# Will this change to a Trainium2 kernel pass its check?

The kernel runs 3 model parts in a row (granite350, mixerl, yuan) on the 8 cores of one Trainium2 chip. It is written with Tile and Bass and kept as a source tree under src/, which a build step joins into one file. The check builds it, runs it in the instruction-level simulator with the race detector on, and compares the outputs with a reference. The source before the change passes.

## The change

~~~diff
--- a/src/order.py
+++ b/src/order.py
@@ -1,26 +1,25 @@
 ORDER = [
-  ("consts",), ("squares", 0),  ("idle", 8), ("turn", 0), ("scales", 0), ("squares", 1), ("prepare",), ("scales", 1),  ("idle", 12), ("turn", 1), ("project", 0), ("project", 1),
-   ("others",), ("squares", 2), ("split", 0), ("split", 1), ("squares", 4), ("peak", 0, 0), ("turn", 2), ("turn", 3), ("scales", 2), ("row", 0),
-  ("project", 2), ("weights", 0), ("peak", 1, 0), ("squares", 3), ("scales", 3), ("row", 1), ("split", 2), ("norm", 0), ("scales", 4),
-  ("project", 3), ("turn", 4), ("mix", 0), ("weights", 1), ("peak", 2, 0), ("norm", 1), ("peak", 2, 1), ("squares", 6), ("squares", 5),
-  ("split", 3), ("send", 0), ("project", 4), ("row", 2), ("scales", 6), ("scales", 5), ("peak", 3, 0), ("mix", 1), ("weights", 2), ("peak", 3, 1),
-  ("split", 4), ("norm", 2), ("turn", 5), ("clear", 0), ("resid", 0), ("turn", 6), ("row", 3), ("mix", 2), ("send", 1),  ("rturn", 0), ("project", 5),
-  ("peak", 4, 0), ("weights", 3), ("send", 2), ("squares", 7), ("split", 5), ("norm", 3), ("peak", 4, 1), ("clear", 1), ("resid", 1), ("peak", 4, 2),
-   ("idle", 7), ("rturn", 1),  ("idle", 7), ("gate", 0), ("peak", 4, 3), ("turn", 7), ("project", 6), ("scales", 7), ("hturn", 0), ("mix", 3), ("send", 3), ("row", 4),
-  ("clear", 2), ("resid", 2),  ("down", 0), ("peak", 5, 0), ("project", 7), ("split", 6), ("peak", 5, 1), ("rturn", 2), ("gate", 1), ("peak", 5, 2),
-  ("weights", 4), ("norm", 4), ("peak", 5, 3), ("hturn", 1), ("resid", 3), ("mix", 4), ("row", 5),  ("idle", 6), ("gate", 2), ("send", 4), ("peak", 6, 0),
-  ("split", 7), ("down", 1), ("peak", 6, 1), ("hturn", 2), ("rturn", 3), ("peak", 6, 2), ("add", 0), ("fold", 0), ("down", 2), ("peak", 6, 3),
-  ("weights", 5), ("row", 6), ("resid", 4), ("peak", 7, 0), ("norm", 5), ("add", 1), ("peak", 7, 1), ("add", 2), ("peak", 7, 2), ("fold", 1),
-  ("mix", 5), ("peak", 7, 3), ("fold", 2),  ("idle", 5), ("weights", 6), ("mstat", 0, 1), ("row", 7), ("mstat", 0, 0), ("send", 5), ("mstat", 0, 2), ("norm", 6),
-  ("resid", 5), ("rturn", 4), ("mix", 6), ("mvec",), ("weights", 7), ("home", 0), ("mcenter", 0), ("mscale", 0), ("norm", 7), ("fold", 3), ("mup",), ("mix", 7),
-  ("gate", 3), ("mdn", 0), ("fold", 4), ("mdn", 1), ("mstat", 1, 0), ("send", 6), ("send", 7), ("hturn", 3), ("mdn", 2), ("mstat", 1, 1),
-  ("mstat", 1, 2), ("down", 3), ("gate", 4), ("rturn", 5), ("hturn", 4), ("mcenter", 1), ("mscale", 1),  ("idle", 24), ("add", 3), ("mout",), ("fold", 5),
-  ("down", 4), ("resid", 6), ("gate", 5), ("fold", 6), ("resid", 7), ("fold", 7), ("rturn", 6), ("mcup", 0), ("mcup", 1), ("mcup", 3), ("hturn", 5),
-  ("mcup", 2), ("mcdn", 0), ("mbias",), ("add", 4), ("rturn", 7), ("mcdn", 1), ("gate", 6), ("mcdn", 2),  ("idle", 6), ("madd", 0), ("down", 5), ("mhand", 0),
-   ("idle", 9), ("madd", 1),  ("idle", 6), ("hturn", 6), ("mhand", 1), ("down", 6),  ("idle", 7), ("gate", 7), ("hturn", 7), ("madd", 2), ("down", 7), ("add", 5), ("add", 6), ("add", 7), ("home", 1), ("show", 0),
-  ("yscale", 0), ("ygate", 0, 0), ("yhid", 0, 0), ("yscale", 1), ("ygate", 0, 1), ("yhid", 0, 1), ("ygate", 1, 1), ("yturn", 0),
-  ("ygate", 1, 0), ("yhid", 1, 0), ("yhid", 1, 1), ("ydn", 0, 0), ("yturn", 1), ("ydn", 0, 1), ("ydn", 1, 0), ("yadd", 0, 0), 
-  ("ydn", 1, 1), ("show", 1), ("yadd", 1, 0), ("yadd", 0, 1),  ("idle", 12), ("yadd", 1, 1),
- ("show", 2),
+    ("consts",), ("squares", 0), ("scales", 0), ("prepare",), ("idle", 8), ("turn", 0), ("squares", 1), ("idle", 6), ("turn", 1), ("project", 0), ("squares", 2), ("scales", 1),
+    ("project", 1), ("split", 0), ("others",), ("turn", 2), ("squares", 3), ("split", 1), ("scales", 2), ("peak", 0, 0), ("row", 0), ("squares", 4),
+    ("project", 2), ("peak", 1, 0), ("scales", 4), ("weights", 0), ("norm", 0), ("row", 1), ("split", 2), ("mix", 0), ("weights", 1), ("send", 0),
+    ("norm", 1), ("mix", 1), ("peak", 2, 0), ("turn", 3), ("squares", 7), ("scales", 3), ("peak", 2, 1), ("squares", 5), ("turn", 4), ("row", 2),
+    ("project", 3), ("resid", 0), ("split", 3), ("send", 1), ("rturn", 0), ("project", 4), ("scales", 5), ("peak", 3, 0), ("weights", 2), ("turn", 5),
+    ("peak", 3, 1), ("split", 4), ("norm", 2), ("resid", 1), ("squares", 6), ("scales", 7), ("mix", 2), ("project", 5), ("row", 3), ("gate", 0),
+    ("send", 2), ("peak", 4, 0), ("turn", 6), ("weights", 3), ("rturn", 1), ("peak", 4, 1), ("hturn", 0), ("split", 5), ("scales", 6), ("project", 6),
+    ("norm", 3), ("peak", 4, 2), ("down", 0), ("mix", 3), ("peak", 4, 3), ("resid", 2), ("row", 4), ("rturn", 2), ("gate", 1), ("peak", 5, 0),
+    ("split", 6), ("weights", 4), ("hturn", 1), ("send", 3), ("norm", 4), ("peak", 5, 1), ("clear", 0), ("turn", 7), ("peak", 5, 2), ("down", 1),
+    ("peak", 5, 3), ("row", 5), ("gate", 2), ("peak", 6, 0), ("add", 0), ("fold", 0), ("peak", 6, 1), ("hturn", 2), ("mstat", 0, 0), ("mix", 4),
+    ("down", 2), ("peak", 6, 2), ("add", 1), ("project", 7), ("send", 4), ("fold", 1), ("peak", 6, 3), ("weights", 5), ("norm", 5), ("row", 6),
+    ("split", 7), ("resid", 3), ("mix", 5), ("peak", 7, 0), ("add", 2), ("peak", 7, 1), ("mstat", 0, 1), ("send", 5), ("fold", 2), ("rturn", 3),
+    ("mstat", 0, 2), ("peak", 7, 2), ("weights", 6), ("norm", 6), ("peak", 7, 3), ("fold", 3), ("row", 7), ("mix", 6), ("clear", 1), ("mvec",),
+    ("mcenter", 0), ("mscale", 0), ("send", 6), ("weights", 7), ("norm", 7), ("fold", 4), ("mup",), ("mix", 7), ("resid", 4), ("gate", 3), ("mdn", 0),
+    ("mdn", 1), ("mstat", 1, 0), ("mdn", 2), ("mstat", 1, 1), ("mstat", 1, 2), ("fold", 5), ("hturn", 3), ("rturn", 4), ("down", 3), ("mcenter", 1),
+    ("mscale", 1), ("home", 0), ("resid", 5), ("mout",), ("gate", 4), ("clear", 2), ("fold", 6), ("send", 7), ("hturn", 4), ("rturn", 5),
+    ("resid", 6), ("add", 3), ("down", 4), ("fold", 7), ("rturn", 6), ("mcup", 1), ("mcup", 3), ("mcup", 2), ("resid", 7), ("mcup", 0), ("rturn", 7),
+    ("mcdn", 0), ("add", 4), ("mcdn", 1), ("gate", 5), ("mcdn", 2), ("hturn", 5), ("mbias",), ("madd", 0), ("gate", 6), ("madd", 1), ("mhand", 0),
+    ("mhand", 1), ("down", 5), ("madd", 2), ("hturn", 6), ("gate", 7), ("down", 6), ("ygate", 0, 0), ("yscale", 0), ("yhid", 0, 0), ("hturn", 7),
+    ("down", 7), ("yscale", 1), ("ygate", 0, 1), ("yhid", 0, 1), ("add", 5), ("add", 6), ("yturn", 0), ("add", 7), ("home", 1), ("show", 0),
+    ("ydn", 0, 0), ("ydn", 0, 1), ("ygate", 1, 0), ("ygate", 1, 1), ("yhid", 1, 0), ("yhid", 1, 1), ("yadd", 0, 0), ("yturn", 1), ("yadd", 0, 1),
+    ("ydn", 1, 0), ("ydn", 1, 1), ("show", 1), ("yadd", 1, 0), ("yadd", 1, 1), ("show", 2),
 ]
 
~~~

## Review

The diff replaces the whole ORDER list in src/order.py, moving steps such as clear, home, send and scales. Which files and lines in src/ read ORDER, and where are its step names turned into calls?

~~~text
$ grep -rnE 'ORDER|"(clear|home|send|scales|squares|others|idle|prepare|show|mhand|mvec|resid|consts)"|def (clear|home|send|scales|squares|others|idle|prepare|show|mhand|mvec|resid|consts)' src
src/outputs.py:4:def send(k, g, at, left):
src/outputs.py:13:def show(k, g, at, left):
src/schedule.py:7:    "consts": consts.emit, "idle": group.idle, "clear": consts.clear, "prepare": prepare.fold, "others": prepare.others, "squares": scales.squares, "scales": scales.scales, "turn": front.turn, "project": front.project, "split": front.split,
src/schedule.py:8:    "peak": attend.peak, "row": attend.row, "weights": attend.weights, "norm": attend.norm, "mix": attend.mix, "send": output.send_mix,
src/schedule.py:9:    "resid": output.residual, "rturn": output.turn, "gate": ffn.gate, "hturn": ffn.turn, "down": ffn.down, "add": granite_finish.add, "home": outputs.send, "show": outputs.show,
src/schedule.py:10:    "mvec": mixer_prepare.spread, "mstat": norm.stats, "mcenter": norm.center, "mscale": norm.scale, "mup": tokens.up, "mdn": tokens.down,
src/schedule.py:12:    "mhand": mixer_finish.hand_over,
src/schedule.py:22:    for what, *args in order.ORDER:
src/common/arena.py:35:    ("consts", CONSTS, None), ("granite_w", GRANITE_W, None), ("mixer_w", MIXER_W, None), ("yuan_w", YUAN_W, None), ("kept", KEPT, None),
src/common/home.py:6:def send(k, sends):
src/common/consts.py:27:def clear(k, i, at, left):
src/common/pe.py:14:def idle(k, n, at, left):
src/common/pe.py:15:    left["idle"] = n
src/common/pe.py:18:    for _ in range(left.pop("idle", 0)):
src/order.py:1:ORDER = [
src/order.py:2:  ("consts",), ("squares", 0),  ("idle", 8), ("turn", 0), ("scales", 0), ("squares", 1), ("prepare",), ("scales", 1),  ("idle", 12), ("turn", 1), ("project", 0), ("project", 1),
src/order.py:3:   ("others",), ("squares", 2), ("split", 0), ("split", 1), ("squares", 4), ("peak", 0, 0), ("turn", 2), ("turn", 3), ("scales", 2), ("row", 0),
src/order.py:4:  ("project", 2), ("weights", 0), ("peak", 1, 0), ("squares", 3), ("scales", 3), ("row", 1), ("split", 2), ("norm", 0), ("scales", 4),
src/order.py:5:  ("project", 3), ("turn", 4), ("mix", 0), ("weights", 1), ("peak", 2, 0), ("norm", 1), ("peak", 2, 1), ("squares", 6), ("squares", 5),
src/order.py:6:  ("split", 3), ("send", 0), ("project", 4), ("row", 2), ("scales", 6), ("scales", 5), ("peak", 3, 0), ("mix", 1), ("weights", 2), ("peak", 3, 1),
src/order.py:7:  ("split", 4), ("norm", 2), ("turn", 5), ("clear", 0), ("resid", 0), ("turn", 6), ("row", 3), ("mix", 2), ("send", 1),  ("rturn", 0), ("project", 5),
src/order.py:8:  ("peak", 4, 0), ("weights", 3), ("send", 2), ("squares", 7), ("split", 5), ("norm", 3), ("peak", 4, 1), ("clear", 1), ("resid", 1), ("peak", 4, 2),
src/order.py:9:   ("idle", 7), ("rturn", 1),  ("idle", 7), ("gate", 0), ("peak", 4, 3), ("turn", 7), ("project", 6), ("scales", 7), ("hturn", 0), ("mix", 3), ("send", 3), ("row", 4),
src/order.py:10:  ("clear", 2), ("resid", 2),  ("down", 0), ("peak", 5, 0), ("project", 7), ("split", 6), ("peak", 5, 1), ("rturn", 2), ("gate", 1), ("peak", 5, 2),
src/order.py:11:  ("weights", 4), ("norm", 4), ("peak", 5, 3), ("hturn", 1), ("resid", 3), ("mix", 4), ("row", 5),  ("idle", 6), ("gate", 2), ("send", 4), ("peak", 6, 0),
src/order.py:13:  ("weights", 5), ("row", 6), ("resid", 4), ("peak", 7, 0), ("norm", 5), ("add", 1), ("peak", 7, 1), ("add", 2), ("peak", 7, 2), ("fold", 1),
src/order.py:14:  ("mix", 5), ("peak", 7, 3), ("fold", 2),  ("idle", 5), ("weights", 6), ("mstat", 0, 1), ("row", 7), ("mstat", 0, 0), ("send", 5), ("mstat", 0, 2), ("norm", 6),
src/order.py:15:  ("resid", 5), ("rturn", 4), ("mix", 6), ("mvec",), ("weights", 7), ("home", 0), ("mcenter", 0), ("mscale", 0), ("norm", 7), ("fold", 3), ("mup",), ("mix", 7),
src/order.py:16:  ("gate", 3), ("mdn", 0), ("fold", 4), ("mdn", 1), ("mstat", 1, 0), ("send", 6), ("send", 7), ("hturn", 3), ("mdn", 2), ("mstat", 1, 1),
src/order.py:17:  ("mstat", 1, 2), ("down", 3), ("gate", 4), ("rturn", 5), ("hturn", 4), ("mcenter", 1), ("mscale", 1),  ("idle", 24), ("add", 3), ("mout",), ("fold", 5),
src/order.py:18:  ("down", 4), ("resid", 6), ("gate", 5), ("fold", 6), ("resid", 7), ("fold", 7), ("rturn", 6), ("mcup", 0), ("mcup", 1), ("mcup", 3), ("hturn", 5),
src/order.py:19:  ("mcup", 2), ("mcdn", 0), ("mbias",), ("add", 4), ("rturn", 7), ("mcdn", 1), ("gate", 6), ("mcdn", 2),  ("idle", 6), ("madd", 0), ("down", 5), ("mhand", 0),
src/order.py:20:   ("idle", 9), ("madd", 1),  ("idle", 6), ("hturn", 6), ("mhand", 1), ("down", 6),  ("idle", 7), ("gate", 7), ("hturn", 7), ("madd", 2), ("down", 7), ("add", 5), ("add", 6), ("add", 7), ("home", 1), ("show", 0),
src/order.py:23:  ("ydn", 1, 1), ("show", 1), ("yadd", 1, 0), ("yadd", 0, 1),  ("idle", 12), ("yadd", 1, 1),
src/order.py:24: ("show", 2),
src/granite350/output.py:5:def send_mix(k, t, at, left):
src/granite350/output.py:12:def residual(k, t, at, left):
src/granite350/prepare.py:22:def others(k, at, left):
src/granite350/scales.py:4:def squares(k, t, at, left):
src/granite350/scales.py:10:    left["squares", t] = left["junk"] = (k.act, act + 1)
(43 lines in all)
~~~

ORDER is read at src/schedule.py:22; clear is src/common/consts.py:27 and home is outputs.send, which shares a name with src/common/home.py:6. The diff moves all three clear steps later. Which memory does clear write, on which engine, and what does it wait for?

~~~text
$ cat -n src/common/consts.py | sed -n '1,60p'
1	from src.common.isa import A
2	FAR = -(2.0**100)
3	def emit(k, at, left):
4	    nc, t = k.nc, k.t
5	    pe, act, dve, pool = at
6	    nc.vector.memset(t.ones[:], 1.0).then_inc(k.dve, 1)
7	    nc.gpsimd.memset(t.blank[:], 0.0).then_inc(k.pool, 1)
8	    nc.vector.memset(t.neg[:], FAR).then_inc(k.dve, 1)
9	    nc.vector.wait_ge(k.dve, dve + 1)
10	    nc.vector.tensor_copy(t.onesb[:], t.ones[:]).then_inc(k.dve, 1)
11	    nc.vector.wait_ge(k.dve, dve + 2)
12	    nc.vector.tensor_copy(t.negb[:], t.neg[:]).then_inc(k.dve, 1)
13	    nc.vector.memset(t.half[:], -0.5).then_inc(k.dve, 1)
14	    nc.gpsimd.wait_ge(k.dve, dve + 3)
15	    nc.gpsimd.affine_select(out=t.ident[:], in_=t.onesb[:], pattern=[[-1, 128]], compare_op=A.is_equal, fill=0.0, base=0, channel_multiplier=1).then_inc(k.pool, 1)
16	    nc.gpsimd.wait_ge(k.dve, dve + 5)
17	    nc.gpsimd.affine_select(out=t.mask[:], in_=t.negb[:], pattern=[[1, 128]], compare_op=A.is_gt, fill=0.0, base=0, channel_multiplier=-1).then_inc(k.pool, 1)
18	    for h in range(2):
19	        nc.gpsimd.affine_select(out=t.mask_t[:, h], in_=t.negb[:], pattern=[[-1, 128]], compare_op=A.is_gt, fill=0.0, base=0, channel_multiplier=1).then_inc(k.pool, 1)
20	    nc.vector.memset(t.g_k[64:128, :], 0.0).then_inc(k.dve, 1)
21	    nc.vector.memset(t.g_q[64:128], 0.0).then_inc(k.dve, 1)
22	    nc.vector.wait_ge(k.dve, dve + 6)
23	    nc.vector.memset(t.g_k[64:65, :], 1.0).then_inc(k.dve, 1)
24	    nc.vector.memset(t.g_v[:, :, 64:65], 1.0).then_inc(k.dve, 1)
25	    left["ident"], left["masks"], left["operands"] = (k.pool, pool + 2), (k.pool, pool + 5), (k.dve, dve + 9)
26	    return pe, act, dve + 9, pool + 5
27	def clear(k, i, at, left):
28	    k.nc.gpsimd.memset((k.t.g_yall0, k.t.g_yall1, k.t.m_yall)[i][:], 0.0).then_inc(k.pool, 1)
29	    k.nc.gpsimd.wait_ge(k.pool, at[3] + 1)
30	    return at[0], at[1], at[2], at[3] + 1
~~~

The grep placed the loop over ORDER at src/schedule.py:22 but did not show how a step gets its waits. How does the loop pass the at and left arguments, and what does it do around each step of the diff's list?

~~~text
$ cat -n src/schedule.py | sed -n '1,60p'
1	from src import order, outputs
2	from src.common import consts, pe as group, stream
3	from src.granite350 import attend, ffn, finish as granite_finish, front, output, plan as granite_plan, prepare, scales
4	from src.mixerl import channels, finish as mixer_finish, norm, plan as mixer_plan, prepare as mixer_prepare, tokens
5	from src.yuan import down, fold, gate, plan as yuan_plan
6	STEPS = {
7	    "consts": consts.emit, "idle": group.idle, "clear": consts.clear, "prepare": prepare.fold, "others": prepare.others, "squares": scales.squares, "scales": scales.scales, "turn": front.turn, "project": front.project, "split": front.split,
8	    "peak": attend.peak, "row": attend.row, "weights": attend.weights, "norm": attend.norm, "mix": attend.mix, "send": output.send_mix,
9	    "resid": output.residual, "rturn": output.turn, "gate": ffn.gate, "hturn": ffn.turn, "down": ffn.down, "add": granite_finish.add, "home": outputs.send, "show": outputs.show,
10	    "mvec": mixer_prepare.spread, "mstat": norm.stats, "mcenter": norm.center, "mscale": norm.scale, "mup": tokens.up, "mdn": tokens.down,
11	    "mout": channels.hand_out, "mbias": channels.add_bias, "mcup": channels.up, "mcdn": channels.down, "madd": mixer_finish.add,
12	    "mhand": mixer_finish.hand_over,
13	    "fold": fold.fold, "yscale": gate.scales, "ygate": gate.gate, "yhid": gate.hidden, "yturn": gate.turn, "ydn": down.down, "yadd": down.add,
14	}
15	def run(k):
16	    for load in granite_plan.loads(k):
17	        stream.issue(k, load)
18	    stream.trickle(k, mixer_plan.loads(k) + yuan_plan.loads(k))
19	    left = {("bank", b): (k.pe, 0) for b in range(8)}
20	    left["junk"], left["rotation"] = (k.act, 0), (k.dve, 0)
21	    at = (0, 0, 0, 0)
22	    for what, *args in order.ORDER:
23	        at = STEPS[what](k, *args, at, left)
~~~

The clear lines show a gpsimd memset of g_yall0, g_yall1 or m_yall with no wait ahead, and the loop adds none. In the diff clear 2 now follows home 0. Where are these three tiles, their home and their readers or remote writers named in src/?

~~~text
$ grep -rnE 'yall|zeroed|cleared|home|g_ysum|m_ysum' src
src/outputs.py:1:from src.common import home
src/outputs.py:7:        home.send(k, [(left["y0", OUT[0][1] - 1], m.g_yall0, flat(m.g_y[:, OUT[0][0] : OUT[0][1]]), k.y0_in[0])])
src/outputs.py:11:        home.send(k, [(last[0], m.g_yall1, flat(m.g_y[:, a:b]), k.y0_in[1]), (last[1], m.m_yall, flat(m.m_y[:]), k.y1_in)])
src/outputs.py:16:        home.landed(k, [(k.y0_in[0], 1)], 0)
src/outputs.py:17:        inc(k.shown["g_yall0"], 1)
src/outputs.py:19:        home.landed(k, [(k.y0_in[1], 1), (k.y1_in, 1)], 3)
src/outputs.py:20:        inc(k.shown["g_yall1"], 1)
src/outputs.py:21:        inc(k.shown["m_yall"], 1)
src/outputs.py:25:            inc(k.shown[f"y_yall{i}"], 1)
src/outputs.py:29:    for out, (a, b), slots in ((outs[0], OUT[0], m.g_yall0), (outs[0], OUT[1], m.g_yall1), (outs[1], (0, 3), m.m_yall)):
src/outputs.py:31:    for i, slots in enumerate((m.y_yall0, m.y_yall1)):
src/schedule.py:9:    "resid": output.residual, "rturn": output.turn, "gate": ffn.gate, "hturn": ffn.turn, "down": ffn.down, "add": granite_finish.add, "home": outputs.send, "show": outputs.show,
src/common/kit.py:16:    k.shown = {n: tc.alloc_semaphore(f"shown {n}", fresh=True) for n in ("g_yall0", "g_yall1", "m_yall", "y_yall0", "y_yall1")}
src/common/arena.py:11:    "m_bs": ((2, 3, 6), F32), "m_bg": ((2, 8, 18), F32), "g_yall0": ((8, 384), BF), "g_yall1": ((8, 640), BF), "m_yall": ((8, 384), BF),
src/common/arena.py:33:YUAN_OUT = {"y_y": ((2, 2, 128), BF), "y_yall0": ((2, 8, 128), BF), "y_yall1": ((2, 8, 128), BF)}
src/common/home.py:10:        home = get_cc_xor_peer_info(arm.logical, rank)
src/common/home.py:11:        assert home.peer_dma_mask.bit_count() == ENGINES[rank]
src/common/home.py:14:            g.remote_dma(slots[:, rank], block, landed, k.posted, home.peer_pid, home.peer_routing_id, home.peer_dma_mask)
src/common/consts.py:28:    k.nc.gpsimd.memset((k.t.g_yall0, k.t.g_yall1, k.t.m_yall)[i][:], 0.0).then_inc(k.pool, 1)
src/order.py:15:  ("resid", 5), ("rturn", 4), ("mix", 6), ("mvec",), ("weights", 7), ("home", 0), ("mcenter", 0), ("mscale", 0), ("norm", 7), ("fold", 3), ("mup",), ("mix", 7),
src/order.py:20:   ("idle", 9), ("madd", 1),  ("idle", 6), ("hturn", 6), ("mhand", 1), ("down", 6),  ("idle", 7), ("gate", 7), ("hturn", 7), ("madd", 2), ("down", 7), ("add", 5), ("add", 6), ("add", 7), ("home", 1), ("show", 0),
src/build.py:88:            home, new = load(self.modules[n.value.id]).resolve(n.attr, at)
src/build.py:90:            top and self.strong.add(home)
src/build.py:94:                home, new = self.resolve(n.id, at)
src/build.py:96:                top and self.strong.add(home)
src/yuan/down.py:23:    exchange.gather(k, (m.y_yall0, m.y_yall1)[i][:, h], m.y_y[:, i, h], k.y2_in[i])
~~~

The grep for step names also found a table of regions at src/common/arena.py:35, with consts and weights as entries. Where is memory placed for the tiles that clear writes, and which entries share bytes?

~~~text
$ cat -n src/common/arena.py | sed -n '1,70p'
1	from types import SimpleNamespace
2	from src.common.isa import BANK, BF, F32, P
3	CONSTS = {
4	    "ident": ((128,), BF), "mask": ((128,), BF), "mask_t": ((2, 128), BF), "ones": ((128,), F32), "neg": ((128,), F32),
5	    "onesb": ((128,), BF), "negb": ((128,), BF), "half": ((8,), F32), "blank": ((512,), BF), "rows": ((128,), BF), "cols": ((28,), F32),
6	}
7	GRANITE_W = {"g_wo": ((8, 128), BF), "g_wgu": ((8, 512), BF), "g_wd": ((2, 1024), BF)}
8	MIXER_W = {"m_wtu": ((3, 512), BF), "m_wtd": ((4, 384), BF), "m_wup": ((8, 512), BF), "m_wdn": ((4, 1024), BF), "m_row": ((5, 128), BF), "m_vec": ((5, 128), BF)}
9	YUAN_W = {"y_w": ((8, 1376), BF), "y_wd": ((6, 2048), BF), "y_stage": ((2, 1376), BF), "y_fold": ((2, 688), F32)}
10	KEPT = {
11	    "m_bs": ((2, 3, 6), F32), "m_bg": ((2, 8, 18), F32), "g_yall0": ((8, 384), BF), "g_yall1": ((8, 640), BF), "m_yall": ((8, 384), BF),
12	    "g_y": ((8, 128), BF), "m_y": ((3, 128), BF), "part": ((3, 1024), BF), "parts": ((3, 8, 128), BF),
13	}
14	GRANITE_FRONT = {
15	    "g_x": ((8, 1024), BF), "g_wqkv": ((8, 256), BF), "g_gain": ((8,), BF), "g_ga": ((8,), F32), "g_cs": ((8, 3, 32), BF),     "g_rstd": ((8,), F32), "g_junk": ((1024,), BF), "g_xt": ((2, 8, 128), BF), "g_ss": ((8,), F32), "g_csr": ((2, 3, 32), F32), "g_t1": ((3, 2, 32), F32), "g_t2": ((3, 2, 32), F32),
16	    "g_qk": ((2, 192), BF), "g_q": ((8, 2, 128), BF), "g_k": ((1024,), BF), "g_v": ((8, 66), BF), "g_nmx": ((2, 2), F32),
17	    "g_nm": ((2,), BF), "g_p": ((8, 2, 128), BF), "g_rs": ((2,), F32), "g_mixn": ((128,), BF),
18	}
19	GRANITE_FFN = {
20	    "g_xs": ((8, 128), BF), "g_mix": ((8, 128), BF), "g_mixg": ((3, 8, 128), BF), "g_x1n": ((8, 128), F32), "g_x1b": ((2, 128), BF),
21	    "g_junk1": ((8, 128), BF), "g_x1": ((8, 65), F32), "g_x1g": ((3, 8, 65), F32), "g_hr": ((8,), F32), "g_cc": ((8,), F32),
22	    "g_th": ((256,), F32), "g_tmp": ((256,), F32), "g_hid": ((256,), BF), "g_hidt": ((2, 128), BF),
23	}
24	MIXER = {
25	    "m_mv": ((3, 2), F32), "m_rs": ((3,), F32), "m_h": ((3, 128), F32), "m_hb": ((3, 128), BF),
26	    "m_u": ((4, 128), BF), "m_x2": ((3, 128), F32), "m_h2t": ((384,), BF), "m_h2g": ((8, 384), BF), "m_hid": ((4, 384), BF),
27	    "m_junk": ((2, 128), BF), "y_t": ((130,), F32), "y_g": ((8, 130), F32),
28	}
29	YUAN = {
30	    "y_hr": ((2,), F32), "y_cc": ((2,), F32), "y_th": ((2, 688), F32), "y_tmp": ((2, 688), F32), "y_hid": ((2, 688), BF),
31	    "y_hidt": ((2, 6, 128), BF),
32	}
33	YUAN_OUT = {"y_y": ((2, 2, 128), BF), "y_yall0": ((2, 8, 128), BF), "y_yall1": ((2, 8, 128), BF)}
34	LAYOUT = [
35	    ("consts", CONSTS, None), ("granite_w", GRANITE_W, None), ("mixer_w", MIXER_W, None), ("yuan_w", YUAN_W, None), ("kept", KEPT, None),
36	    ("front", GRANITE_FRONT, None), ("ffn", GRANITE_FFN, None), ("mixer", MIXER, "front"), ("yuan", {**MIXER, **YUAN}, "front"), ("yuan_out", YUAN_OUT, "ffn"),
37	]
38	SIZE = {BF: 2, F32: 4}
39	FRONT, PEAKS, WEIGHTS, MIXED, GATE = (0, 1), 2, (3, 4), 5, (6, 7)
40	HIDDEN, MIXED_UP = (0, 1, 2, 3), (4, 5)
41	def bytes_of(shape, dtype):
42	    n = SIZE[dtype]
43	    for d in shape:
44	        n *= d
45	    return (n + 31) // 32 * 32
46	def offsets():
47	    base, end, out = {}, 0, {}
48	    for region, tensors, on in LAYOUT:
49	        at = base[region] = end if on is None else base[on]
50	        for name, (shape, dtype) in tensors.items():
51	            out[name] = at
52	            at += bytes_of(shape, dtype)
53	        end = max(end, at)
54	    return out, end
55	def slab_of(nc):
56	    return nc.sbuf_tensor("slab", [P, offsets()[1] // 4], F32)
57	def open_slab(nc):
58	    table, size = offsets()
59	    start = nc.sbuf_base - size
60	    assert start % 32 == 0
61	    return SimpleNamespace(
62	        **{name: nc.alloc_sbuf_tensor_at(name, [P, *shape], dtype, offset=start + table[name])
63	           for _, tensors, _ in LAYOUT for name, (shape, dtype) in tensors.items()})
64	def open_banks(nc):
65	    return [nc.alloc_psum_tensor(f"bank{i}", [P, BANK], F32) for i in range(8)]
~~~

Arena places the g_yall tiles and m_yall in kept, shared with nothing, while MIXER and YUAN overlay front; the remote writes to g_yall0, g_yall1 and m_yall are home.send lines in src/outputs.py. Where are remote sends, exchanges and gathers made, and which landed counts are waited for in src/?

~~~text
$ grep -rnE 'exchange\.|remote_dma|landed|prior|parts\.|\.posted' src
src/main.py:17:            nc.gpsimd.wait_ge(k.sent, 39 * exchange.PIECE)
src/main.py:18:            nc.gpsimd.wait_ge(k.told, 22 * exchange.CREDIT)
src/outputs.py:16:        home.landed(k, [(k.y0_in[0], 1)], 0)
src/outputs.py:19:        home.landed(k, [(k.y0_in[1], 1), (k.y1_in, 1)], 3)
src/common/parts.py:9:        nc.vector.wait_ge(k.parts_ok[s], exchange.CREDIT * (q // SLOTS))
src/common/parts.py:10:        nc.scalar.wait_ge(k.parts_ok[s], exchange.CREDIT * (q // SLOTS))
src/common/parts.py:18:    exchange.scatter(k, k.t.parts[:, s], k.t.part[:, s], k.parts_in[s])
src/common/parts.py:24:    nc.tensor.wait_ge(k.parts_in[s], exchange.PIECE * (q // SLOTS + 1))
src/common/parts.py:31:        exchange.credit(k, k.parts_ok[q % SLOTS])
src/common/kit.py:8:    k.sent, k.told, k.posted = (nc.alloc_semaphore(n) for n in ("sent", "told", "posted"))
src/common/home.py:12:        for ready, slots, block, landed in sends:
src/common/home.py:14:            g.remote_dma(slots[:, rank], block, landed, k.posted, home.peer_pid, home.peer_routing_id, home.peer_dma_mask)
src/common/home.py:15:def landed(k, waits, posts):
src/common/home.py:22:            g.wait_ge(k.posted, posts * ENGINES[rank])
src/common/rms.py:9:def scale(k, at, sums, out, eps, landed):
src/common/rms.py:12:    nc.vector.wait_ge(*landed)
src/common/rms.py:16:def gate_scales(k, at, sums, half_r, scale_u, eps, landed):
src/common/rms.py:17:    pe, act, dve, pool = scale(k, at, sums, half_r, 4 * eps, landed)
src/common/exchange.py:2:def gather(k, out, mine, landed, pattern="R p f -> S p R f", **sizes):
src/common/exchange.py:3:    sent = k.nc.gpsimd.remote_dma_broadcast_einops(out, mine, remote_sem=landed, local_sem=k.sent, repeat=pattern, sizes=sizes or None)
src/common/exchange.py:5:def scatter(k, out, mine, landed):
src/common/exchange.py:6:    sent = k.nc.gpsimd.remote_dma_broadcast_einops(out, mine, remote_sem=landed, local_sem=k.sent, rearrange="R p (S f) -> S p R f")
src/granite350/output.py:9:        nc.gpsimd.wait_ge(k.mix_ok[s], exchange.CREDIT * (t // SLOTS))
src/granite350/output.py:10:    exchange.gather(k, m.g_mixg[:, s], m.g_mix[:, t], k.mix_in[s])
src/granite350/output.py:19:    nc.tensor.wait_ge(k.mix_in[s], exchange.PIECE * (t // SLOTS + 1))
src/granite350/output.py:46:        nc.gpsimd.wait_ge(k.x1_ok[s], exchange.CREDIT * (t // SLOTS))
src/granite350/output.py:47:    exchange.gather(k, m.g_x1g[:, s], m.g_x1[:, t], k.x1_in[s])
src/granite350/output.py:50:        exchange.credit(k, k.mix_ok[s])
src/granite350/finish.py:7:    pe, act, dve, pool = parts.collect(k, parts.GRANITE[t], at, GATE[0], left)
src/granite350/finish.py:11:    parts.release(k, parts.GRANITE[t], left)
src/granite350/ffn.py:9:    landed = (k.x1_in[s], exchange.PIECE * (t // SLOTS + 1))
src/granite350/ffn.py:11:    at = rms.gate_scales(k, at, m.g_x1g[:, s, :, 64:65].rearrange("p r o -> p (r o)"), half_r, scale, EPS, landed)
src/granite350/ffn.py:16:    nc.tensor.wait_ge(*landed)
src/granite350/ffn.py:46:    at = parts.spread(k, parts.GRANITE[t], (pe + 2, act, dve, pool), banks, left)
src/granite350/ffn.py:49:        exchange.credit(k, k.x1_ok[s])
src/mixerl/norm.py:13:        exchange.gather(k, m.m_bg[:, n], m.m_bs[:, n].rearrange("p i s -> p (i s)"), k.stat_in[n])
src/mixerl/norm.py:18:    nc.vector.wait_ge(k.stat_in[n], exchange.PIECE)
src/mixerl/channels.py:19:    exchange.gather(k, m.m_h2g[:], m.m_h2t[:], k.h2_in)
src/mixerl/channels.py:34:    nc.tensor.wait_ge(k.h2_in, exchange.PIECE)
src/mixerl/channels.py:52:    return parts.spread(k, parts.MIXER[i], (pe + 2, act, dve, pool), banks, left)
(50 lines in all)
~~~

Home.send is called at src/outputs.py:7 and 11. What does src/common/home.py wait for before it writes another core's slots, and is anything there tied to the clear steps?

~~~text
$ cat -n src/common/home.py | sed -n '1,40p'
1	from concourse.replica_groups import get_cc_xor_peer_info
2	from src.common.isa import CORES
3	ARMS = 128
4	ENGINES = (16, 16, 16, 16, 8, 8, 8, 8)
5	TOTAL = sum(ENGINES)
6	def send(k, sends):
7	    g = k.nc.gpsimd
8	    for arm in g.switch_core_id(n=ARMS):
9	        rank = arm.logical % CORES
10	        home = get_cc_xor_peer_info(arm.logical, rank)
11	        assert home.peer_dma_mask.bit_count() == ENGINES[rank]
12	        for ready, slots, block, landed in sends:
13	            g.wait_ge(*ready)
14	            g.remote_dma(slots[:, rank], block, landed, k.posted, home.peer_pid, home.peer_routing_id, home.peer_dma_mask)
15	def landed(k, waits, posts):
16	    g = k.nc.gpsimd
17	    for arm in g.switch_core_id(n=ARMS):
18	        rank = arm.logical % CORES
19	        for sem, count in waits if rank == 0 else ():
20	            g.wait_ge(sem, count * TOTAL)
21	        if posts:
22	            g.wait_ge(k.posted, posts * ENGINES[rank])
~~~

Home.py waits for readiness at the sender and nothing from the receiver. The grep also showed parts.spread and collect using fixed numbers parts.GRANITE[t] and parts.MIXER[i]. Which step order do those numbers assume, and what does each credit and scatter wait for?

~~~text
$ cat -n src/common/parts.py | sed -n '1,45p'
1	from src.common import exchange, pe as group
2	from src.common.isa import P
3	SLOTS, PIECES = 3, 15
4	GRANITE, MIXER, YUAN = (0, 1, 2, 3, 4, 8, 9, 10), (5, 6, 7), (11, 12, 13, 14)
5	def spread(k, q, at, banks, left):
6	    nc, s = k.nc, q % SLOTS
7	    pe, act, dve, pool = at
8	    if q >= SLOTS:
9	        nc.vector.wait_ge(k.parts_ok[s], exchange.CREDIT * (q // SLOTS))
10	        nc.scalar.wait_ge(k.parts_ok[s], exchange.CREDIT * (q // SLOTS))
11	    nc.vector.wait_ge(k.pe, pe - 1)
12	    nc.vector.tensor_copy(k.t.part[:, s, 0:512], k.banks[banks[0]][:]).then_inc(k.dve, 1)
13	    nc.scalar.wait_ge(k.pe, pe)
14	    nc.scalar.copy(k.t.part[:, s, 512:1024], k.banks[banks[1]][:]).then_inc(k.act, 1)
15	    left["bank", banks[0]], left["bank", banks[1]] = (k.dve, dve + 1), (k.act, act + 1)
16	    nc.gpsimd.wait_ge(k.dve, dve + 1)
17	    nc.gpsimd.wait_ge(k.act, act + 1)
18	    exchange.scatter(k, k.t.parts[:, s], k.t.part[:, s], k.parts_in[s])
19	    return pe, act + 1, dve + 1, pool
20	def collect(k, q, at, bank, left):
21	    nc, s = k.nc, q % SLOTS
22	    nc.tensor.wait_ge(*left["bank", bank])
23	    group.fill(k, bank, left)
24	    nc.tensor.wait_ge(k.parts_in[s], exchange.PIECE * (q // SLOTS + 1))
25	    group.total(nc, k.banks[bank][:, 0:P], k.t.parts[:, s], k.t.ident).then_inc(k.pe, 1)
26	    left["parts read", q] = (k.pe, at[0] + 1)
27	    return at[0] + 1, at[1], at[2], at[3]
28	def release(k, q, left):
29	    if q + SLOTS < PIECES:
30	        k.nc.gpsimd.wait_ge(*left["parts read", q])
31	        exchange.credit(k, k.parts_ok[q % SLOTS])
~~~

In src/granite350/output.py, lines 9 and 46 wait on credits ahead of the gathers at lines 10 and 47, and line 50 gives a credit. The diff moves send and resid. Which credit does each need?

~~~text
$ cat -n src/granite350/output.py | sed -n '1,70p'
1	from src.common import columns, exchange, pe as group
2	from src.common.arena import GATE
3	from src.common.isa import A, BF, F, P
4	from src.granite350.config import RESIDUAL, SLOTS, TILES
5	def send_mix(k, t, at, left):
6	    nc, m, s = k.nc, k.t, t % SLOTS
7	    nc.gpsimd.wait_ge(*left["mix", t])
8	    if t >= SLOTS:
9	        nc.gpsimd.wait_ge(k.mix_ok[s], exchange.CREDIT * (t // SLOTS))
10	    exchange.gather(k, m.g_mixg[:, s], m.g_mix[:, t], k.mix_in[s])
11	    return at
12	def residual(k, t, at, left):
13	    nc, m, s = k.nc, k.t, t % SLOTS
14	    pe, act, dve, pool = at
15	    b = k.banks[GATE[0]][:, 0:P]
16	    nc.tensor.wait_ge(*left["bank", GATE[0]])
17	    group.fill(k, GATE[0], left)
18	    nc.tensor.wait_ge(k.load["w_o"], 16)
19	    nc.tensor.wait_ge(k.mix_in[s], exchange.PIECE * (t // SLOTS + 1))
20	    group.product(nc, b, [(m.g_mixg[:, s, r], m.g_wo[:, r]) for r in range(8)]).then_inc(k.pe, 1)
21	    nc.vector.wait_ge(k.load["xs"], 16)
22	    nc.vector.wait_ge(k.pe, pe + 1)
23	    nc.vector.scalar_tensor_tensor(out=m.g_x1n[:, t], in0=b, scalar=RESIDUAL, in1=m.g_xs[:, t], op0=A.mult, op1=A.add).then_inc(k.dve, 1)
24	    nc.vector.wait_ge(k.dve, dve + 1)
25	    nc.vector.tensor_copy(m.g_x1b[:, t % 2], m.g_x1n[:, t]).then_inc(k.dve, 1)
26	    nc.scalar.wait_ge(k.dve, dve + 1)
27	    stat = m.g_x1[:, t, 64:65]
28	    nc.scalar.activation(out=m.g_junk1[:, t], in_=m.g_x1n[:, t], func=F.Square, scale=2.0**-4, accum_out=stat).then_inc(k.act, 1)
29	    left["bank", GATE[0]] = (k.dve, dve + 1)
30	    left["x1", t], left["mix read", t] = (k.dve, dve + 2), (k.pe, pe + 1)
31	    return pe + 1, act + 1, dve + 2, pool
32	def turn(k, t, at, left):
33	    nc, m, s = k.nc, k.t, t % SLOTS
34	    pe, act, dve, pool = at
35	    b = k.banks[GATE[1]][:].bitcast(BF)[:, 0:P]
36	    nc.tensor.wait_ge(*left["bank", GATE[1]])
37	    group.fill(k, GATE[1], left)
38	    nc.tensor.wait_ge(*left["x1", t])
39	    group.turn(nc, b, [m.g_x1b[:, t % 2]], m.ident).then_inc(k.pe, 1)
40	    nc.scalar.wait_ge(*left["columns"])
41	    nc.scalar.wait_ge(k.pe, pe + 1)
42	    nc.scalar.activation(out=m.g_x1[:, t, 0:64].bitcast(BF), in_=b, func=F.Copy, scale=columns.col(k, "g_m")).then_inc(k.act, 1)
43	    left["bank", GATE[1]] = (k.act, act + 1)
44	    nc.gpsimd.wait_ge(k.act, act + 1)
45	    if t >= SLOTS:
46	        nc.gpsimd.wait_ge(k.x1_ok[s], exchange.CREDIT * (t // SLOTS))
47	    exchange.gather(k, m.g_x1g[:, s], m.g_x1[:, t], k.x1_in[s])
48	    if t + SLOTS < TILES:
49	        nc.gpsimd.wait_ge(*left["mix read", t])
50	        exchange.credit(k, k.mix_ok[s])
51	    return pe + 1, act + 1, dve, pool
~~~

The home grep showed outputs.send at src/outputs.py:7 and 11 waiting on a left entry, and show waiting for landings. For which left entry does home 0 wait?

~~~text
$ cat -n src/outputs.py | sed -n '1,40p'
1	from src.common import home
2	from src.common.exchange import PIECE
3	from src.granite350.plan import OUT
4	def send(k, g, at, left):
5	    m, flat = k.t, lambda x: x.rearrange("p t n -> p (t n)")
6	    if g == 0:
7	        home.send(k, [(left["y0", OUT[0][1] - 1], m.g_yall0, flat(m.g_y[:, OUT[0][0] : OUT[0][1]]), k.y0_in[0])])
8	    else:
9	        a, b = OUT[1]
10	        last = max((left["y0", t] for t in range(a, b)), key=lambda x: x[1]), max((left["y1", i] for i in range(3)), key=lambda x: x[1])
11	        home.send(k, [(last[0], m.g_yall1, flat(m.g_y[:, a:b]), k.y0_in[1]), (last[1], m.m_yall, flat(m.m_y[:]), k.y1_in)])
12	    return at
13	def show(k, g, at, left):
14	    inc = k.nc.gpsimd.sem_inc
15	    if g == 0:
16	        home.landed(k, [(k.y0_in[0], 1)], 0)
17	        inc(k.shown["g_yall0"], 1)
18	    elif g == 1:
19	        home.landed(k, [(k.y0_in[1], 1), (k.y1_in, 1)], 3)
20	        inc(k.shown["g_yall1"], 1)
21	        inc(k.shown["m_yall"], 1)
22	    else:
23	        for i in range(2):
24	            k.nc.gpsimd.wait_ge(k.y2_in[i], 2 * PIECE)
25	            inc(k.shown[f"y_yall{i}"], 1)
26	    return at
27	def store(k, outs):
28	    m, by_core = k.t, lambda out: out.rearrange("(t p) (r d) -> p r t d", p=128, r=8)
29	    for out, (a, b), slots in ((outs[0], OUT[0], m.g_yall0), (outs[0], OUT[1], m.g_yall1), (outs[1], (0, 3), m.m_yall)):
30	        k.nc.sync.dma_start(out=by_core(out)[:, :, a:b], in_=slots[:].rearrange("p r (t d) -> p r t d", d=128))
31	    for i, slots in enumerate((m.y_yall0, m.y_yall1)):
32	        k.nc.sync.dma_start(out=outs[2][i * 128 : i * 128 + 128], in_=slots[:].rearrange("p h r d -> p (h r d)"))
~~~

Parts.py showed fixed numbers 5 to 7 for the mixer: in the diff add 2, 3 and 4 precede mcdn 0, 1 and 2, and madd 0 precedes down 5, so each credit comes first. Output.py showed credits satisfied likewise. The diff puts turn 2 between project 1 and split 1: do turn, project and split share banks there?

~~~text
$ cat -n src/granite350/front.py | sed -n '1,75p'
1	from src.common import pe as group
2	from src.common.arena import FRONT
3	from src.common.isa import A, BF, P
4	def turn(k, t, at, left):
5	    nc, m = k.nc, k.t
6	    pe, act, dve, pool = at
7	    bank = FRONT[t % 2]
8	    b, to = k.banks[bank][:].bitcast(BF), m.g_xt[:, t % 2].rearrange("p c n -> p (c n)")
9	    nc.tensor.wait_ge(*left["ident"])
10	    nc.tensor.wait_ge(*left["bank", bank])
11	    group.fill(k, bank, left)
12	    nc.tensor.wait_ge(k.load[f"x{t}"], 16)
13	    group.turn(nc, b, [m.g_x[:, t, c::8] for c in range(8)], m.ident).then_inc(k.pe, 1)
14	    if t % 2 == 0:
15	        nc.vector.wait_ge(k.pe, pe + 1)
16	        nc.vector.tensor_copy(to, b).then_inc(k.dve, 1)
17	        left["x turned", t] = left["bank", bank] = (k.dve, dve + 1)
18	        return pe + 1, act, dve + 1, pool
19	    nc.scalar.wait_ge(k.pe, pe + 1)
20	    nc.scalar.copy(to, b).then_inc(k.act, 1)
21	    left["x turned", t] = left["bank", bank] = (k.act, act + 1)
22	    return pe + 1, act + 1, dve, pool
23	def project(k, t, at, left):
24	    nc, m = k.nc, k.t
25	    pe, act, dve, pool = at
26	    bank = FRONT[t % 2]
27	    qkv = k.banks[bank][:, 0:256]
28	    rstd = m.g_rstd[:, t : t + 1]
29	    nc.tensor.wait_ge(*left["x turned", t])
30	    for folded in left["w_qkv"]:
31	        nc.tensor.wait_ge(*folded)
32	    group.product(nc, qkv, [(m.g_xt[:, t % 2, c], m.g_wqkv[:, c]) for c in range(8)]).then_inc(k.pe, 1)
33	    nc.gpsimd.wait_ge(*left["rstd", t])
34	    nc.gpsimd.wait_ge(*left["tables"])
35	    nc.gpsimd.tensor_scalar(out=m.g_csr[:, t % 2], in0=m.g_cs[:, t], scalar1=rstd, scalar2=None, op0=A.mult).then_inc(k.pool, 1)
36	    nc.vector.wait_ge(k.pool, pool + 1)
37	    nc.vector.wait_ge(k.pe, pe + 1)
38	    nc.vector.tensor_scalar(out=m.g_v[:, t, 0:64], in0=qkv[:, 192:256], scalar1=rstd, scalar2=None, op0=A.mult).then_inc(k.dve, 1)
39	    z = qkv[:, 0:192].rearrange("p (h s n) -> p h s n", h=3, s=2)
40	    cos = m.g_csr[:, t % 2, 0:1].unsqueeze(1).broadcast_to([P, 3, 2, 32])
41	    nc.vector.wait_ge(*left["rotation"])
42	    nc.vector.tensor_tensor(out=m.g_t1[:], in0=z, in1=cos, op=A.mult).then_inc(k.dve, 1)
43	    for s in range(2):
44	        sin = m.g_csr[:, t % 2, 1 + s : 2 + s].broadcast_to([P, 3, 32])
45	        nc.vector.tensor_tensor(out=m.g_t2[:, :, s], in0=z[:, :, 1 - s], in1=sin, op=A.mult).then_inc(k.dve, 1)
46	    nc.vector.wait_ge(k.dve, dve + 4)
47	    nc.vector.tensor_tensor(out=m.g_qk[:, t % 2].rearrange("p (h s n) -> p h s n", h=3, s=2), in0=m.g_t1[:], in1=m.g_t2[:], op=A.add).then_inc(k.dve, 1)
48	    left["v", t], left["rotated", t] = (k.dve, dve + 1), (k.dve, dve + 5)
49	    left["rotation"] = left["rotated", t]
50	    return pe + 1, act, dve + 5, pool + 1
51	def split(k, t, at, left):
52	    nc, m = k.nc, k.t
53	    pe, act, dve, pool = at
54	    bank = k.banks[FRONT[t % 2]][:].bitcast(BF)
55	    nc.tensor.wait_ge(*left["rotated", t])
56	    group.turn(nc, bank, [m.g_qk[:, t % 2, h * 64 : h * 64 + 64] for h in range(3)], m.ident).then_inc(k.pe, 1)
57	    nc.scalar.wait_ge(k.pe, pe + 1)
58	    nc.scalar.copy(m.g_q[0:64, t].rearrange("p h n -> p (h n)"), bank[0:64, 0:256]).then_inc(k.act, 1)
59	    nc.scalar.copy(m.g_k[0:64, t * P : t * P + P], bank[0:64, 256:384]).then_inc(k.act, 1)
60	    left["qk", t] = left["bank", FRONT[t % 2]] = (k.act, act + 2)
61	    return pe + 1, act + 2, dve, pool
~~~

Turn, project and split share FRONT[t % 2]; in the diff turn t+2 always follows split t (for turn 7, split 5), so the bank is free. Line 35 of front.py leans on rstd, and scales 6 is placed after project 5. The diff also puts ygate 0,0 before yscale 0: do src/yuan/gate.py's banks, scratch tiles and waits allow that?

~~~text
$ cat -n src/yuan/gate.py | sed -n '1,75p'
1	from src.common import exchange, pe as group, rms, swiglu
2	from src.common.isa import BF, P
3	from src.yuan.config import BLOCKS, EPS, HIDDEN
4	HALF = HIDDEN // 2
5	def scales(k, i, at, left):
6	    m = k.t
7	    sums = m.y_g[:, :, P + i : P + i + 1].rearrange("p r o -> p (r o)")
8	    at = rms.gate_scales(k, at, sums, m.y_hr[:, i : i + 1], m.y_cc[:, i : i + 1], EPS, (k.yt_in, exchange.PIECE))
9	    left["y scales", i] = at[3]
10	    return at
11	def gate(k, i, h, at, left):
12	    nc, m = k.nc, k.t
13	    pe, act, dve, pool = at
14	    x = [m.y_g[:, r, 64 * i : 64 * i + 64].bitcast(BF) for r in range(8)]
15	    nc.tensor.wait_ge(*left["bank", 4 * i + h])
16	    group.fill(k, 4 * i + h, left)
17	    nc.tensor.wait_ge(k.fold, 16)
18	    nc.tensor.wait_ge(k.yt_in, exchange.PIECE)
19	    for b, c in ((4 * i + h, h * HALF), (4 * i + 2 + h, HIDDEN + h * HALF)):
20	        nc.tensor.wait_ge(*left["bank", b])
21	        group.product(nc, k.banks[b][:, 0:HALF], [(x[r], m.y_w[:, r, c : c + HALF]) for r in range(8)]).then_inc(k.pe, 1)
22	    left["gates", i, h] = pe
23	    return pe + 2, act, dve, pool
24	def hidden(k, i, h, at, left):
25	    m, cols, pe = k.t, slice(h * HALF, h * HALF + HALF), left["gates", i, h]
26	    b = [k.banks[4 * i + 2 * j + h][:, 0:HALF] for j in range(2)]
27	    scaled = left["y scales", i]
28	    at = swiglu.activate(k, at, b[0], b[1], m.y_hr[:, i : i + 1], m.y_cc[:, i : i + 1], m.y_th[:, i, cols], m.y_tmp[:, i, cols], m.y_hid[:, i, cols], (scaled, scaled, pe + 1, pe + 2))
29	    left["bank", 4 * i + h] = left["bank", 4 * i + 2 + h] = left["y hidden", i, h] = (k.dve, at[2])
30	    return at
31	def turn(k, i, at, left):
32	    nc, m = k.nc, k.t
33	    pe, act, dve, pool = at
34	    b = k.banks[4 * i][:].bitcast(BF)
35	    for h in range(2):
36	        nc.tensor.wait_ge(*left["y hidden", i, h])
37	    group.turn(nc, b, [m.y_hid[:, i, a : a + n] for a, n in BLOCKS], m.ident).then_inc(k.pe, 1)
38	    nc.scalar.wait_ge(k.pe, pe + 1)
39	    nc.scalar.copy(m.y_hidt[:, i, 0:5].rearrange("p j n -> p (j n)"), b[:, 0:640]).then_inc(k.act, 1)
40	    nc.scalar.copy(m.y_hidt[0:48, i, 5], b[0:48, 640:768]).then_inc(k.act, 1)
41	    left["y turned", i] = left["bank", 4 * i] = (k.act, act + 2)
42	    return pe + 1, act + 2, dve, pool
~~~

Gate.py showed that ygate waits itself for left bank, fold and yt_in, while yhid is what needs the scales, and yhid 0,0 still follows yscale 0; scratch is indexed by tile. Yturn 1 writes bank 4 and yadd 0,0 now precedes it; the bank of yadd was not read, so that stays open. Does the changed kernel pass?

## Verdict

1. The change alters ORDER alone; schedule.py:22-23 emits in that order, so waits follow it.
2. Clears: consts.py:28 has no wait ahead. Arena.py:10-13 and 35 put the three tiles in kept, which nothing overlays. Outputs.py:7 and 11 write them remotely and home.py:13-14 waits for nothing from the receiver. Clear 0 precedes down 2, whose scatter add 2 and home 0 need; clears 1 and 2 precede down 7, whose scatter add 7 and home 1 need. Consts.py:29 holds gpsimd until the memset ends. Clear 2 after home 0 is harmless, since m_yall is written in home 1.
3. Parts: parts.py:9 needs the credit of piece q-3. Add 2, 3, 4 precede mcdn 0, 1, 2; madd 0, 1, 2 precede down 5, 6, 7; yadd 0,0 precedes ydn 1,1. No cycle there.
4. Output.py:9 and 46: rturn t-3 precedes send t and down t-3 precedes rturn t.
5. Front.py:7-18: turn t+2 follows split t throughout.
6. Front.py:35: scales 6 follows project 5, likely covering g_csr for project 7; the scales file was not read.
7. Gate.py:14-18: ygate needs no scales, and yhid follows yscale.
8. Open: yturn 1 (gate.py:34-37) takes bank 4 after yadd 0,0, whose bank was not read; norm, mixer and ffn bodies also. These are weighed as likely safe. The clears weigh most and are ordered: passes.

Forecast: passes.

## The check

~~~text
tile_stack_granite350_mixerl_yuan.py: 37 modules, 1054 lines
Relative error of output 0 in the simulator: 1.579e-03
Relative error of output 1 in the simulator: 3.309e-03
Relative error of output 2 in the simulator: 4.403e-03
1 passed
~~~

## What the pass rests on

The kernel passed, with errors of 1.579e-03, 3.309e-03 and 4.403e-03, which does not show why; the bank of yadd stays unread. Step 2 of the verdict leans on clear 2 standing ahead of down 7 and home 1. Does the check fail when clear 2 alone moves behind home 1?

The order of clear 2 ahead of home 1 guards m_yall. The memset at src/common/consts.py:28 has no wait before it, and home.send writes the same tile remotely without asking the receiver. With clear 2 placed after home 1, the remote writes to m_yall are already under way when gpsimd reaches the memset, and nothing orders the two before show 1 waits for y1_in. The kernel should fail with a data race on m_yall between the memset and a remote write.

~~~diff
--- a/src/order.py
+++ b/src/order.py
@@ -14,11 +14,11 @@
     ("mstat", 0, 2), ("peak", 7, 2), ("weights", 6), ("norm", 6), ("peak", 7, 3), ("fold", 3), ("row", 7), ("mix", 6), ("clear", 1), ("mvec",),
     ("mcenter", 0), ("mscale", 0), ("send", 6), ("weights", 7), ("norm", 7), ("fold", 4), ("mup",), ("mix", 7), ("resid", 4), ("gate", 3), ("mdn", 0),
     ("mdn", 1), ("mstat", 1, 0), ("mdn", 2), ("mstat", 1, 1), ("mstat", 1, 2), ("fold", 5), ("hturn", 3), ("rturn", 4), ("down", 3), ("mcenter", 1),
-    ("mscale", 1), ("home", 0), ("resid", 5), ("mout",), ("gate", 4), ("clear", 2), ("fold", 6), ("send", 7), ("hturn", 4), ("rturn", 5),
+    ("mscale", 1), ("home", 0), ("resid", 5), ("mout",), ("gate", 4), ("fold", 6), ("send", 7), ("hturn", 4), ("rturn", 5),
     ("resid", 6), ("add", 3), ("down", 4), ("fold", 7), ("rturn", 6), ("mcup", 1), ("mcup", 3), ("mcup", 2), ("resid", 7), ("mcup", 0), ("rturn", 7),
     ("mcdn", 0), ("add", 4), ("mcdn", 1), ("gate", 5), ("mcdn", 2), ("hturn", 5), ("mbias",), ("madd", 0), ("gate", 6), ("madd", 1), ("mhand", 0),
     ("mhand", 1), ("down", 5), ("madd", 2), ("hturn", 6), ("gate", 7), ("down", 6), ("ygate", 0, 0), ("yscale", 0), ("yhid", 0, 0), ("hturn", 7),
-    ("down", 7), ("yscale", 1), ("ygate", 0, 1), ("yhid", 0, 1), ("add", 5), ("add", 6), ("yturn", 0), ("add", 7), ("home", 1), ("show", 0),
+    ("down", 7), ("yscale", 1), ("ygate", 0, 1), ("yhid", 0, 1), ("add", 5), ("add", 6), ("yturn", 0), ("add", 7), ("home", 1), ("clear", 2), ("show", 0),
     ("ydn", 0, 0), ("ydn", 0, 1), ("ygate", 1, 0), ("ygate", 1, 1), ("yhid", 1, 0), ("yhid", 1, 1), ("yadd", 0, 0), ("yturn", 1), ("yadd", 0, 1),
     ("ydn", 1, 0), ("ydn", 1, 1), ("show", 1), ("yadd", 1, 0), ("yadd", 1, 1), ("show", 2),
 ]
~~~

The build should succeed, and the run should end in a data race reported by the race detector (RaceCondition) on m_yall, between the gpsimd memset of clear 2 and a remote write of home 1.

~~~text
tile_stack_granite350_mixerl_yuan.py: 37 modules, 1054 lines
E   concourse.bass_interp.WorkerRaceCondition: Worker process crashed during simulation: 1 (exit code 1)
E   Worker 1 raised bass_rust.RaceCondition: Multi-core race on timed_kernel/m_yall_122: prior op issued by core 0, current op issued by core 0 (detected on core 0)
E   WRITE(timed_kernel/m_yall_122) without proper synchronization with prior op WRITE(timed_kernel/m_yall_122) that updates y1_in to 16, but this WRITE only waited on y1_in >= 0.
E   Prior Instruction I-3151 :  PL RemoteDMAHostgenTriggerAnt wait:S[dve]>=205 out=[dt.bfloat16@timed_kernel/m_yall_122_set:[[3072, 128], [1, 384]]] in=[dt.bfloat16@timed_kernel/m_y_124_set:[[384, 128], [1, 384]]] local_sem_update=SyncUpdate(sync_type='semaphore', id=137, ant_name='posted', update_mode='sem-add-imm', update_value=16, update_reg=None) dma_engine_masks=[65535] alu_ops=[0] n_srcs=[1] n_dsts=[1] dst_core_ids=[4] dst_routing_ids=[0] dst_write_sems=[162] dst_write_sem_names=['y1_in'] src_core_ids=[256] src_read_sems=[256] src_read_sem_names=['']  layer=timed_kernel
E   Current Instruction I-3768 :  PL Memset out=[dt.bfloat16@timed_kernel/m_yall_122_set:[[3072, 128], [1, 3072]]] mode=Const constant=0  update:S[pool]++1 layer=timed_kernel
E   Prior WRITE AP: PhysicalAccessPattern(ap=[[3072, 128], [1, 384]], offset=0, dtype=dt.bfloat16, dynamic_ap_info=None, memref='timed_kernel/m_yall_122', memsetref='timed_kernel/m_yall_122_set', shape_register=None, bass_ap=None)
E   Current WRITE AP: PhysicalAccessPattern(ap=[[3072, 128], [1, 3072]], offset=0, dtype=dt.bfloat16, dynamic_ap_info=None, memref='timed_kernel/m_yall_122', memsetref='timed_kernel/m_yall_122_set', shape_register=None, bass_ap=None)
E   Shadow view of prior WRITE:995
E   Shadow view of current WRITE:1001
E   Prior Instruction Traceback:
E     File "test_sim_stack_granite350_mixerl_yuan.py", line 1161, in test_tile_stack_granite350_mixerl_yuan
E       _rtest()
E     File "test_sim_stack_granite350_mixerl_yuan.py", line 867, in test_tile_stack_granite350_mixerl_yuan
E       _ret = tile_stack_granite350_mixerl_yuan_kernel(tc, ins, outs)
E     File "src/main.py:16, in tile_stack_granite350_mixerl_yuan_kernel
E       schedule__run(k)
E     File "src/schedule.py:23, in schedule__run
E       at = schedule__STEPS[what](k, *args, at, left)
E     File "src/outputs.py:11, in outputs__send
E       common_home__send(k, [(last[0], m.g_yall1, flat(m.g_y[:, a:b]), k.y0_in[1]), (last[1], m.m_yall, flat(m.m_y[:]), k.y1_in)])
E     File "src/common/home.py:14, in common_home__send
E       g.remote_dma(slots[:, rank], block, landed, k.posted, home.peer_pid, home.peer_routing_id, home.peer_dma_mask)
E   Current Instruction Traceback:
E     File "test_sim_stack_granite350_mixerl_yuan.py", line 1161, in test_tile_stack_granite350_mixerl_yuan
E       _rtest()
E     File "test_sim_stack_granite350_mixerl_yuan.py", line 867, in test_tile_stack_granite350_mixerl_yuan
E       _ret = tile_stack_granite350_mixerl_yuan_kernel(tc, ins, outs)
E     File "src/main.py:16, in tile_stack_granite350_mixerl_yuan_kernel
E       schedule__run(k)
E     File "src/schedule.py:23, in schedule__run
E       at = schedule__STEPS[what](k, *args, at, left)
E     File "src/common/consts.py:28, in common_consts__clear
E       k.nc.gpsimd.memset((k.t.g_yall0, k.t.g_yall1, k.t.m_yall)[i][:], 0.0).then_inc(k.pool, 1)
E   caused by RuntimeError: in instruction I-3768: OpDebugInfo(OpDebugInfoData { op_name: None, tensorizer_id: None, filename: Some("tile_stack_granite350_mixerl_yuan.py"), lineno: Some(184), bass_funcname: Some("common_consts__clear"), kernel_name: Some("test_tile_stack_granite350_mixerl_yuan:timed_kernel"), 
1 failed
~~~

## Why

The memset at src/common/consts.py:28 has no wait ahead of it, and src/common/home.py:13-14 waits for the sender's data before a remote write, not for the receiver's memset. In the changed src/order.py, clear 2 moves behind home 0 yet stays ahead of down 7 and home 1, which writes m_yall (src/outputs.py:11); that version passed. With clear 2 alone moved behind home 1, the run ended in RaceCondition on m_yall: core 0's remote write, which updates y1_in to 16, against core 0's memset, which had waited only on y1_in >= 0. The runs do not isolate down 7's part in this, clear 0, clear 1, the parts credits or bank 4 in yturn 1. In these runs, m_yall cleared ahead of home 1 held, and m_yall cleared between home 1 and show 0 raced.

Read before the verdict: src/common/consts.py:1-60, src/schedule.py:1-60, src/common/arena.py:1-70, src/common/home.py:1-40, src/common/parts.py:1-45, src/granite350/output.py:1-70, src/outputs.py:1-40, src/granite350/front.py:1-75, src/yuan/gate.py:1-75.
